# Will this change to a Trainium2 kernel pass its check?

The kernel runs 3 model parts in a row (fnetb, mingru, cerebras) on the 8 cores of one Trainium2 chip. It is written with Tile and Bass and kept as a source tree under src/, which a build step joins into one file. The check builds it, runs it in the instruction-level simulator with the race detector on, and compares the outputs with a reference. The source before the change passes.

## The change

~~~diff
--- a/src/common/exchange.py
+++ b/src/common/exchange.py
@@ -41,6 +41,8 @@
         self.cast.arrives(G.remote_dma_broadcast_local_sem_inc)
         arrived.arrives(16)
         if settle:
+            for k in range(1, 9):
+                G.wait_ge(arrived.sem, 2 * k)
             wait(G, *self.cast.now)
         c.pool.by(G.nop())
     def arms(self, send, landed=None):
--- a/src/plan.py
+++ b/src/plan.py
@@ -25,6 +25,6 @@
     first, y, o = [*up, *down, *keys(0, 2), *gates[:1]], sides[:3], sides[3:]
     rows = [*tables, *early_rows, lambda: load_rows(core), *(row for pair in zip(first, small) for row in pair), *first[len(small) :]]
     rows += [*gates[1:], *keys(2, 4), *y, *o, *keys(4, 7), *gated[:2], *early(0, 2), *keys(7, 10), *gated[2:], *gated_down, *early(2, 8)]
-    rows += [*keys(10, 16), *later(8, 13), *heads[:5], ("rows",), *heads[5:], *later(13, 16), *dense[:4], ("mix",), *dense[4:7], ("x",), *dense[7:]]
+    rows += [*keys(10, 16), *later(8, 13), *heads[:5], ("rows",), *heads[5:], *later(13, 16), *dense]
     core.stream.list(rows)
 
~~~

## Review

The diff adds eight waits on arrived.sem in steps of 2 inside the settle branch of src/common/exchange.py, and drops the "mix" and "x" markers from the stream list in src/plan.py. This look reads lines 1-75 of the exchange file: what are arrived, settle and self.cast, and who increments and waits on them?

~~~text
$ cat -n src/common/exchange.py | sed -n '1,75p'
1	from concourse.libnrt import PhysicalAddress
2	from concourse.replica_groups import get_dma_mask_from_physical, logical_to_physical_core_id
3	from src.common import blocks
4	from src.common.tick import Tick, wait
5	ARMS = 128
6	def route(arm, rank):
7	    there = PhysicalAddress.from_phys(logical_to_physical_core_id(arm.logical - arm.logical % 8 + rank))
8	    return dict(pid=there.pnc, routing_id=there.rid, dma_engine_mask=get_dma_mask_from_physical(arm.pa.phys, there.phys))
9	def engines(to):
10	    return bin(to["dma_engine_mask"]).count("1")
11	def share_out(arm, rank):
12	    to, narrow = route(arm, rank), min(route(arm, r)["dma_engine_mask"] for r in range(8))
13	    if to["dma_engine_mask"] != narrow:
14	        to["dma_engine_mask"] &= ~narrow
15	    assert engines(to) == 8, to
16	    return to
17	class Links:
18	    def __init__(self, core):
19	        tick = lambda name: Tick(core.tc, name, fresh=True)
20	        self.core = core
21	        self.sent, self.lent, self.cast, self.read = (tick(n) for n in ("sent", "lent", "cast", "read"))
22	        self.pair, self.shared = ([tick(f"{n}{e}") for e in range(4)] for n in ("pair", "shared"))
23	        self.ends, self.mix, self.x = (tick(n) for n in ("ends_in", "mix_in", "x_in"))
24	        self.hidden = [tick(f"hidden_in{n}") for n in range(3)]
25	        self.rows, self.stats, self.slices = (tick(n) for n in ("rows_in", "stats_in", "slices_in"))
26	        self.calm = {mark: tick(f"calm_{mark}") for mark in ("rows", "mix", "x")}
27	        self.hello = tick("hello")
28	        self.root = [tick(f"root{i}") for i in range(3)]
29	        self.reads = dict.fromkeys(range(8), 0)
30	        self.waited = dict.fromkeys(range(8), 0)
31	    def to_pair(self, arrived, read, theirs, mine):
32	        c = self.core
33	        for arm in c.POOL.switch_core_id(n=ARMS):
34	            c.POOL.remote_dma(theirs, mine, arrived.sem, read.sem, **route(arm, arm.logical % 8 ^ 1))
35	        arrived.arrives(16)
36	        read.arrives(16)
37	        return c.pool.by(c.POOL.nop())
38	    def gather(self, arrived, theirs, mine, settle=True):
39	        c, G = self.core, self.core.POOL
40	        G.remote_dma_broadcast_einops(theirs, mine, arrived.sem, self.cast.sem, repeat="R p f -> S p R f")
41	        self.cast.arrives(G.remote_dma_broadcast_local_sem_inc)
42	        arrived.arrives(16)
43	        if settle:
44	            wait(G, *self.cast.now)
45	        c.pool.by(G.nop())
46	    def arms(self, send, landed=None):
47	        c, after = self.core, dict(self.reads)
48	        for arm in c.POOL.switch_core_id(n=ARMS):
49	            rank = arm.logical % 8
50	            after[rank] = self.reads[rank] + send(arm, rank)
51	            if landed:
52	                if after[rank] > self.waited[rank]:
53	                    c.POOL.wait_ge(self.read.sem, after[rank])
54	                landed(rank)
55	        self.reads = after
56	        if landed:
57	            self.waited = dict(after)
58	        return c.pool.by(c.POOL.nop())
59	    def transfer(self, arm, rank, arrived, theirs, mine, by=route):
60	        to = by(arm, rank)
61	        self.core.POOL.remote_dma(theirs, mine, arrived.sem, self.read.sem, **to)
62	        return engines(to)
63	    def fan_out(self, arrived, theirs, mine, await_=(), calm=False):
64	        G, transfer = self.core.POOL, self.transfer
65	        def send(arm, rank):
66	            return sum(transfer(arm, r, arrived, theirs, mine(r), share_out) for r in range(8)) if rank == blocks.FIRST else 0
67	        def landed(rank):
68	            if calm and rank == blocks.FIRST:
69	                self.rise("rows")
70	            for tick in await_:
71	                G.wait_ge(tick.sem, 8)
72	        return self.arms(send, landed if await_ else None)
73	    def rise(self, mark):
74	        self.core.POOL.nop().then_inc(self.calm[mark].sem, 1)
75	    def calm_down(self, mark):
~~~

That showed gather sends a broadcast with arrived.sem and self.cast.sem, and Links holds ticks calm for rows, mix and x that rise increments at line 74. The markers dropped from src/plan.py carry those names. What do calm_down and the rest of the file do, and what waits on calm?

~~~text
$ cat -n src/common/exchange.py | sed -n '73,130p'
73	    def rise(self, mark):
74	        self.core.POOL.nop().then_inc(self.calm[mark].sem, 1)
75	    def calm_down(self, mark):
76	        self.arms(lambda arm, rank: 0, lambda rank: self.rise(mark) if rank else None)
77	    def to_root(self, i, theirs, mine):
78	        G, arrived = self.core.POOL, self.root[i]
79	        send = lambda arm, rank: self.transfer(arm, 0, arrived, theirs(rank), mine)
80	        return self.arms(send, lambda rank: G.wait_ge(arrived.sem, 96) if rank == 0 else None)
81	    def greet(self, after):
82	        c, t = self.core, self.core.mem["hello"]
83	        v = c.dve.by(c.DVE.memset(t[:, 0:8], 0.0))
84	        wait(c.POOL, c.dve, v)
85	        wait(c.POOL, *after)
86	        send = lambda arm, rank: self.transfer(arm, rank ^ 1, self.hello, t[:, 8:16], t[:, 0:8])
87	        def landed(rank):
88	            c.POOL.wait_ge(self.hello.sem, 16)
89	            if rank != blocks.FIRST:
90	                self.rise("rows")
91	            if rank == 0:
92	                self.rise("mix")
93	                self.rise("x")
94	        self.arms(send, landed)
95	        c.marks = {mark: (tick, tick.arrives(1)) for mark, tick in self.calm.items()}
96	        c.holds(c.dve, t)
97	        c.holds(c.pool, t)
~~~

Lines 73 to 74 of src/common/exchange.py raise calm by one, and greet at line 95 sets c.marks from the calm ticks. This look asks, over the whole of src, where gather, calm, rise, calm_down and the mix and x ticks are called, and which of these pass settle.

~~~text
$ grep -rnE 'gather\(|calm|rise\(|settle|links?\.(mix|x|ends|rows|hidden|stats|slices|cast)\b' src
src/schedule.py:132:    c.links.fan_out(c.links.rows, c.mem["row_in"][:], lambda r: of(keep[:], r))
src/schedule.py:136:    v = c.links.fan_out(c.links.stats, c.mem["stat_in"][:, 0:4], lambda r: of(stat, r), (c.links.rows, c.links.stats), calm=True)
src/schedule.py:137:    c.sliced = c.links.fan_out(c.links.slices, c.mem["x_slice"][:], lambda r: keep[:, 192 * (r % 4) : 192 * (r % 4) + 192], (c.links.slices,))
src/schedule.py:166:    c.links.calm_down("mix")
src/schedule.py:170:    c.links.calm_down("x")
src/common/exchange.py:26:        self.calm = {mark: tick(f"calm_{mark}") for mark in ("rows", "mix", "x")}
src/common/exchange.py:38:    def gather(self, arrived, theirs, mine, settle=True):
src/common/exchange.py:43:        if settle:
src/common/exchange.py:63:    def fan_out(self, arrived, theirs, mine, await_=(), calm=False):
src/common/exchange.py:68:            if calm and rank == blocks.FIRST:
src/common/exchange.py:69:                self.rise("rows")
src/common/exchange.py:73:    def rise(self, mark):
src/common/exchange.py:74:        self.core.POOL.nop().then_inc(self.calm[mark].sem, 1)
src/common/exchange.py:75:    def calm_down(self, mark):
src/common/exchange.py:76:        self.arms(lambda arm, rank: 0, lambda rank: self.rise(mark) if rank else None)
src/common/exchange.py:90:                self.rise("rows")
src/common/exchange.py:92:                self.rise("mix")
src/common/exchange.py:93:                self.rise("x")
src/common/exchange.py:95:        c.marks = {mark: (tick, tick.arrives(1)) for mark, tick in self.calm.items()}
src/mingru/carry.py:29:    c.links.gather(c.links.ends, mem["steps_t"][:], mem["step_t"][:])
src/mingru/carry.py:36:    wait(c.PE, *c.links.ends.now)
src/cerebras/mix.py:27:    c.links.gather(c.links.mix, mem["all_mix"][:], mem["mix_t"][:])
src/cerebras/widen.py:9:        wait(eng, *c.links.x.now)
src/cerebras/dense.py:24:        c.links.gather(c.links.hidden[n], theirs[:], mine, settle=n == 2)
src/cerebras/dense.py:35:        wait(c.PE, *c.links.hidden[n].now)
src/cerebras/out.py:11:    wait(c.PE, *c.links.mix.now)
src/cerebras/out.py:28:    c.links.gather(c.links.x, mem["all_x"][:], x[:])
~~~

The greps show gather called in src/mingru/carry.py:29, src/cerebras/mix.py:27, src/cerebras/dense.py:24 and src/cerebras/out.py:28, and c.marks set at src/common/exchange.py:95. Open hazards: a stuck or short wait on arrived.sem, a second increment source on it, and weight rows on shared queues no longer held by marks. What surrounds the first gather?

~~~text
$ cat -n src/mingru/carry.py | sed -n '1,60p'
1	from concourse import bass, mybir
2	from src.common import blocks
3	from src.common.blocks import FIRST
4	from src.common.tick import wait
5	A = mybir.AluOpType
6	assert FIRST == 2
7	def in_order(core, tile, width):
8	    half = core.rank % 2
9	    flat = tile[:].rearrange("p s c -> p (s c)")
10	    return flat[:, bass.ds(half * width, width)], flat[:, bass.ds((1 - half) * width, width)]
11	def join(core, v):
12	    c, V, step = core, core.DVE, core.mem["step"]
13	    first, second = in_order(c, c.mem["last"], 12)
14	    two = lambda ap: ap.rearrange("p (k f) -> p k f", k=2)
15	    wait(V, c.dve, v)
16	    v = c.dve.by(V.tensor_tensor(two(step[:]), two(first), second[:, 6:12].unsqueeze(1).broadcast_to([128, 2, 6]), op=A.mult))
17	    wait(V, c.dve, v)
18	    v = c.dve.by(V.tensor_tensor(step[:, 0:6], step[:, 0:6], second[:, 0:6], op=A.add))
19	    c.holds(c.dve, step, c.mem["last"])
20	    return v
21	def exchange(core, v):
22	    c, mem, bank = core, core.mem, core.bank[0]
23	    wait(c.PE, c.dve, v)
24	    w = c.pe.by(c.PE.transpose(bank[0:12, 0:128], mem["step"][:], mem["ident32"][:]))
25	    wait(c.DVE, c.pe, w)
26	    v = c.dve.by(c.DVE.tensor_copy(mem["step_t"][:], bank[0:12, 0:128]))
27	    c.cleared = c.dve.by(c.DVE.memset(mem["joined"][:], 0.0))
28	    wait(c.POOL, c.dve, v)
29	    c.links.gather(c.links.ends, mem["steps_t"][:], mem["step_t"][:])
30	    c.holds(c.pe, *c.names("step", "ident32"), bank)
31	    c.holds(c.dve, mem["step_t"])
32	    c.holds(c.pool, mem["step_t"])
33	def receive(core):
34	    c, mem, bank = core, core.mem, core.bank[0]
35	    wait(c.PE, c.dve, c.cleared)
36	    wait(c.PE, *c.links.ends.now)
37	    for r in range(FIRST, 8):
38	        ins = c.PE.transpose(bank[:, 12 * r : 12 * r + 12], mem["steps_t"][:, r, :], mem["ident32"][0:12, 0:12])
39	    c.holds(c.pe, mem["steps_t"], mem["ident32"], bank)
40	    return c.pe.by(ins)
41	def combine(core, received):
42	    c, V, out, joined = core, core.DVE, core.mem["carries"], core.mem["joined"]
43	    steps = c.bank[0][:, 12 * FIRST : 96].rearrange("p (g h k) -> p h k g", g=3, h=2)
44	    wait(V, c.pe, received)
45	    for k in (0, 1):
46	        to = joined[:, k, :].rearrange("p (h f g) -> p h f g", h=2, g=4)[:, :, :, 1:4]
47	        v = c.dve.by(V.tensor_copy(to, steps[:, :, 6 * k : 6 * k + 6]))
48	    wait(V, c.dve, v)
49	    v = c.dve.by(V.tensor_tensor_scan(out[:], joined[:, 1, :], joined[:, 0, :], 0.0, op0=A.mult, op1=A.add))
50	    wait(V, c.dve, v)
51	    entering = out[:, bass.ds(c.rank % 2 * 24 + blocks.of(c.rank) // 2, 6, step=4)]
52	    first, second = in_order(c, c.mem["carry"], 6)
53	    ends, _ = in_order(c, c.mem["last"], 12)
54	    V.tensor_copy(first, entering)
55	    v = c.dve.by(V.tensor_tensor(second, entering, ends[:, 6:12], op=A.mult))
56	    wait(V, c.dve, v)
57	    v = c.dve.by(V.tensor_tensor(second, second, ends[:, 0:6], op=A.add))
58	    c.holds(c.dve, out, joined, *c.names("carry", "last"), c.bank[0])
59	    return v
~~~

src/mingru/carry.py:29 and 36 show PE waits on the full count of ends while the added Pool waits ask for 2, 4 and so on of arrived.sem, which several peers may raise. Does the library contain a detector that judges a wait which different increments could satisfy, and in which file does it lie?

~~~text
$ grep -rnE 'semaphore race|[Ss]emaphore.{0,40}(race|ambig|order)|[Rr]ace.{0,30}semaphore|SemaphoreRace|sem_race' lib/concourse
(library or docs, not printed)
~~~

Yes: the matches point to lib/concourse/race_detector.pyi:42, where SemaphoreRace is declared, and to race_detector.py:11 which binds it. What does the stub say about when a wait is judged racy, in particular a wait at a value below the total that unordered increments from several peers reach?

~~~text
$ cat -n lib/concourse/race_detector.pyi | sed -n '1,80p'
(library or docs, not printed)
~~~

Lines 1-80 of the stub name the SemaphoreRace class and completion proofs carrying a value and remote DMA directions, but give no rule for intermediate values. Do the docs or their pages on semaphores say how a wait met by any of several unordered increments is treated?

~~~text
$ grep -rnE 'SemaphoreRace|semaphore race|(unordered|different|several|concurrent|ambiguous|which).{0,60}increment|increments?.{0,60}(unordered|different|several|concurrent|ambiguous|any order|which)|partial (count|wait)|intermediate' docs
(library or docs, not printed)
~~~

docs/trainium-docs/engines/05-dma-engines.md:152 was matched: for a DMA whose engines count to 16 on a semaphore, a partial count leaves open which bytes are there, and it takes the full 16 to show that all are. It states nothing of the detector. For the other hazard: where does src read the markers and c.marks, and what does the stream do with a marker that is absent?

~~~text
$ grep -rnE 'marks|\("(rows|mix|x)",\)|self\.list|def list|isinstance\(row|all_mix|all_x|row_in' src
src/schedule.py:132:    c.links.fan_out(c.links.rows, c.mem["row_in"][:], lambda r: of(keep[:], r))
src/schedule.py:138:    c.holds(c.pool, *c.names("keep", "row_in", "x_slice", "stat", "stat_in"))
src/common/core.py:19:        self.listed = [self.pe, self.act, self.dve, self.pool, self.first, self.early, self.small, self.late]
src/common/core.py:20:        self.listed += self.table + self.stream.ticks
src/common/core.py:23:        self.marks = {}
src/common/stream.py:27:    def list(self, rows):
src/common/stream.py:47:        if isinstance(row, Load):
src/common/stream.py:53:            if row[0] in c.marks:
src/common/stream.py:54:                wait(c.SP, *c.marks[row[0]])
src/common/stream.py:55:            return row[0] in c.marks
src/common/columns.py:11:    def list(self, tick, names):
src/common/exchange.py:95:        c.marks = {mark: (tick, tick.arrives(1)) for mark, tick in self.calm.items()}
src/plan.py:28:    rows += [*keys(10, 16), *later(8, 13), *heads[:5], ("rows",), *heads[5:], *later(13, 16), *dense[:4], ("mix",), *dense[4:7], ("x",), *dense[7:]]
src/cerebras/mix.py:27:    c.links.gather(c.links.mix, mem["all_mix"][:], mem["mix_t"][:])
src/cerebras/mix.py:28:    c.holds(c.pool, mem["mix_t"], mem["all_mix"])
src/cerebras/intake.py:6:    c, x = core, core.mem["row_in"]
src/cerebras/widen.py:7:    c, mem, x, rows = core, core.mem, core.mem["all_x"], core.mem["wide_rows"]
src/cerebras/plan.py:6:    "row_in": ("act", 16896, (64, 768), BF), "rows_in": ("act", 23040, (64, 768), BF), "stat_in": ("act", 39584, (64, 8), F32),
src/cerebras/plan.py:7:    "all_mix": ("act", 26112, (128, 8, 192), BF),
src/cerebras/plan.py:8:    "all_x": ("act", 18432, (128, 8, 102), F32), "x_sent": ("act", 29600, (128, 102), F32), "h_t": ("act", 3072, (128, 12, 64), BF), "q_t": ("act", 4608, (128, 192), BF),
src/cerebras/out.py:14:        lhsT = mem["all_mix"][:, 2 * g : 2 * g + 2, :].rearrange("p r (b h) -> p h (r b)", h=3)[:, i]
src/cerebras/out.py:18:    c.holds(c.pe, *c.names("ident", "x_slice", "ones", "o_bias", "all_mix"), c.bank[0])
src/cerebras/out.py:28:    c.links.gather(c.links.x, mem["all_x"][:], x[:])
src/cerebras/out.py:30:    c.holds(c.pool, x, mem["all_x"])
~~~

src/common/stream.py:53-55 shows SP waiting on a mark once it is set, and src/plan.py:28 holds the markers. This look asks how the stream issues loads, what else (rings, capacity, tile release) holds the dense loads, and whether something depends on the markers being present.

~~~text
$ cat -n src/common/stream.py | sed -n '1,75p'
1	from src.common.arena import REGION
2	from src.common.tick import Tick, wait, waits
3	UNIT, UNITS, DEPTH = 1536, REGION["ring"][1] // 1536, 6
4	RUN = 1536
5	PART = 2048
6	def cut(out, source):
7	    shape = out.shape
8	    n, d = (1, shape[1]) if len(shape) == 2 else shape[1:]
9	    run = RUN if 2 * d > RUN else None
10	    if len(shape) == 2:
11	        k = -(-2 * d // PART)
12	        return [(out[:, i * d // k : (i + 1) * d // k], source[:, i * d // k : (i + 1) * d // k], run) for i in range(k)]
13	    if run:
14	        return [(out[:, i, :], source[:, i, :], run) for i in range(n)]
15	    step = -(-n // -(-2 * n * d // PART))
16	    return [(out[:, i : min(i + step, n), :], source[:, i : min(i + step, n), :], None) for i in range(0, n, step)]
17	class Load:
18	    def __init__(self, name, source, shape, units, at):
19	        self.name, self.source, self.shape, self.units, self.at = name, source, shape, units, at
20	        self.tensor, self.landed, self.freed = None, [], None
21	class Stream:
22	    def __init__(self, core):
23	        self.core, self.ticks = core, [Tick(core.tc, f"load{i}") for i in range(DEPTH)]
24	        self.rows, self.loads, self.by_name, self.next, self.head, self.issued = [], [], {}, 0, 0, 0
25	        self.flown, self.depth = [], DEPTH
26	        self.placed = []
27	    def list(self, rows):
28	        for row in rows:
29	            if callable(row) or len(row) != 4:
30	                self.rows.append(row)
31	                continue
32	            name, source, shape, units = row
33	            if self.head % UNITS + units > UNITS:
34	                self.head += UNITS - self.head % UNITS
35	            load = Load(name, source, shape, units, self.head)
36	            self.head += units
37	            self.rows.append(load)
38	            self.loads.append(load)
39	            self.by_name[name] = load
40	    def limit(self, depth):
41	        return lambda: setattr(self, "depth", depth)
42	    def pump(self):
43	        while self.next < len(self.rows) and self.write(self.rows[self.next]):
44	            self.next += 1
45	    def write(self, row):
46	        c = self.core
47	        if isinstance(row, Load):
48	            return self.ring_load(row)
49	        if callable(row):
50	            row()
51	            return True
52	        if len(row) == 1:
53	            if row[0] in c.marks:
54	                wait(c.SP, *c.marks[row[0]])
55	            return row[0] in c.marks
56	        if row[4] not in c.free:
57	            return False
58	        self.placed += self.fly(row[3], row[1], row[2], c.free[row[4]])
59	        return True
60	    def fly(self, out, source, tensor, free):
61	        c, raised = self.core, []
62	        for to, piece, run in cut(out, source):
63	            tick = self.ticks[len(self.flown) % DEPTH]
64	            if len(self.flown) >= self.depth:
65	                wait(c.SP, *self.flown[-self.depth])
66	            waits(c.SP, free)
67	            self.flown.append((tick, tick.by(c.SP.dma_start(out=to, in_=piece, max_dma_last_dim=run), 16)))
68	            raised.append(self.flown[-1])
69	            c.holds(tick, tensor)
70	        return raised
71	    def ring_load(self, load):
72	        c, i = self.core, self.issued
73	        over = [x for x in self.loads[:i] if x.at < load.at + load.units - UNITS and x.at + x.units > load.at - UNITS]
74	        if any(x.freed is None for x in over):
75	            return False
~~~

src/common/stream.py:52-55 shows a marker makes SP wait on its mark, and stops the pump at that row while the mark is not set; lines 64-68 and 73-75 still guard load depth, free tiles and ring slots. The stub left the rule on partial counts open. Do the Python sources of the library describe when an intermediate wait counts as racing?

~~~text
$ grep -rnE '(racy|race detector|[Rr]ace).{0,80}(wait|increment|semaphore)|(wait|semaphore).{0,80}(racy|race detector)|wait.{0,60}(satisf|met by|ambiguous)' lib/concourse
(library or docs, not printed)
~~~

The grep pointed to lib/concourse/kernels/custom_comms/ring_one_core_per_chip_plan.py:418-421, which lists conditions on waits and staging semaphores, and to integration.py:438 on detector rejections. Does the passage at line 418 state which increments a wait may be met by, and thus decide waits at 2 to 14?

~~~text
$ cat -n lib/concourse/kernels/custom_comms/ring_one_core_per_chip_plan.py | sed -n '406,450p'
(library or docs, not printed)
~~~

The passage asks, for the pooled receive and staging semaphores of that schedule, that whatever step i+pool adds comes after the wait that used up step i there; it does not treat partial waits in general. gather at src/common/exchange.py:40 raises arrived.sem on receivers. How much does each sender's broadcast add there, and are senders ordered?

~~~text
$ grep -rnE 'remote_dma_broadcast_local_sem_inc|broadcast.{0,80}(increment|remote_sem|\+ ?[0-9]+)|remote_sem.{0,60}(increment|by [0-9]+|by two)|each (sender|peer|core).{0,60}(increment|remote_sem)' lib/concourse/bass.py
(nothing)
~~~

The last grep matched nothing in lib/concourse/bass.py, so those lines did not show how much each sender adds or whether senders are ordered. That stays open, as do the detector's rule for partial waits, a possible self-wait of Pool, and the unread part of the ring loads. Does the check treat the partial waits as a semaphore race?

## Verdict

1. Change: gather with settle makes Pool wait for arrived.sem at 2, 4, ... 16 before the self.cast wait. src/plan.py drops the "mix" and "x" markers.
2. Before: Pool waited on self.cast (exchange.py:43-44). On ends.now, PE waits (carry.py:36); gather records 16 arrivals (exchange.py:42), so the reader asks for the full count.
3. Now: the broadcast carries "S p R f" (exchange.py:40); 8 senders and 16 counts likely mean 2 each. Nothing read orders the senders. Waits at 2 to 14 can be met by whichever senders come first, so different increments meet the same wait. The docs (05-dma-engines.md:152) say of a DMA counted to 16 that a partial count leaves open which bytes are there; they do not speak of the detector at that place. The detector's exact rule was not visible; this weighs most and likely fires as a semaphore race.
4. Deadlock: each Pool sends (line 40) before it waits, so peers' sends are not behind these waits within one gather. Order against other Pool work was not traced in full, open but light.
5. Markers: stream.py:52-55 adds an SP wait, and stops the pump while the mark is not set. Reuse is guarded by free tiles (56-57, 66), depth (64-65) and ring slots (73-75); the rest of ring_load was not read. The mix and x calm increments then have no marker in the list, while "rows" keeps its own; whether the build objects was not read. Open, weighed as unlikely.

Forecast: semaphore race.

## The check

~~~text
tile_stack_fnetb_mingru_cerebras.py: 51 modules, 1692 lines
E   concourse.bass_interp.WorkerRaceCondition: Worker process crashed during simulation: 1 (exit code 1), 2 (exit code 1), 3 (exit code 1), 4 (exit code 1), 5 (exit code 1), 6 (exit code 1), 7 (exit code 1), 8 (exit code 1)
E   Worker 1 raised bass_rust.SemaphoreRace: Pool (I-3576) waits for semaphore $134 ends_in >= 2, which can be met by core 2 (I-3570) (incremented it to 2) and also by core 0 (I-3570) (incremented it to 6): on hardware the wait may pass after either.
E   (The other workers' errors are in this exception's `raised`, and on stderr.)
1 failed
~~~

## Finding the cause

The check answered that it is a semaphore race: ends_in >= 2 can be met by core 2 or by core 0, which raised it to 6. A question left open was what each sender adds. Which partial waits and increments do the other workers' messages in check.log name?

~~~text
$ grep -rnE 'SemaphoreRace|waits for semaphore|can be met|Deadlock|waiting for Sem' check.log
31:bass_rust.SemaphoreRace: core 2 (I-3570) increments semaphore 134:ends_in from 2 to 4 and is ordered neither after Pool (I-3576)'s wait for it >= 2 nor after core 5 (I-3570) (incremented it to 2), which that wait counted: on hardware it may land first and be what that wait saw instead.
47:bass_rust.SemaphoreRace: core 5 (I-3570) increments semaphore 134:ends_in from 2 to 4 and is ordered neither after Pool (I-3576)'s wait for it >= 2 nor after core 2 (I-3570) (incremented it to 2), which that wait counted: on hardware it may land first and be what that wait saw instead.
61:bass_rust.SemaphoreRace: Pool (I-3576) waits for semaphore $134 ends_in >= 2, which can be met by core 2 (I-3570) (incremented it to 2) and also by core 0 (I-3570) (incremented it to 6): on hardware the wait may pass after either.
77:bass_rust.SemaphoreRace: core 2 (I-3570) increments semaphore 134:ends_in from 2 to 4 and is ordered neither after Pool (I-3576)'s wait for it >= 2 nor after core 7 (I-3570) (incremented it to 2), which that wait counted: on hardware it may land first and be what that wait saw instead.
93:bass_rust.SemaphoreRace: core 2 (I-3570) increments semaphore 134:ends_in from 2 to 4 and is ordered neither after Pool (I-3576)'s wait for it >= 2 nor after core 3 (I-3570) (incremented it to 2), which that wait counted: on hardware it may land first and be what that wait saw instead.
109:bass_rust.SemaphoreRace: core 2 (I-3570) increments semaphore 134:ends_in from 2 to 4 and is ordered neither after Pool (I-3576)'s wait for it >= 2 nor after core 6 (I-3570) (incremented it to 2), which that wait counted: on hardware it may land first and be what that wait saw instead.
123:bass_rust.SemaphoreRace: Pool (I-3576) waits for semaphore $134 ends_in >= 2, which can be met by core 2 (I-3570) (incremented it to 2) and also by core 1 (I-3570) (incremented it to 8): on hardware the wait may pass after either.
139:bass_rust.SemaphoreRace: core 2 (I-3570) increments semaphore 134:ends_in from 2 to 4 and is ordered neither after Pool (I-3576)'s wait for it >= 2 nor after core 4 (I-3570) (incremented it to 2), which that wait counted: on hardware it may land first and be what that wait saw instead.
154:E   Worker 1 raised bass_rust.SemaphoreRace: Pool (I-3576) waits for semaphore $134 ends_in >= 2, which can be met by core 2 (I-3570) (incremented it to 2) and also by core 0 (I-3570) (incremented it to 6): on hardware the wait may pass after either.
~~~

The message names ends_in, the tick made at src/common/exchange.py:23 and passed at src/mingru/carry.py:29. Here the senders' broadcasts are not ordered, so a single wait needs a count that every sender reaches together. What do arrives, now and wait do in src/common/tick.py, and is the full count 16 the one that now returns?

~~~text
$ cat -n src/common/tick.py | sed -n '1,60p'
1	class Tick:
2	    def __init__(self, tc, name, fresh=False):
3	        self.sem = tc.alloc_semaphore(name, fresh=fresh)
4	        self.name, self.n, self.base, self.seen = name, 0, 0, {}
5	    def by(self, ins, k=1):
6	        ins.then_inc(self.sem, k)
7	        self.n += k
8	        return self.n
9	    def arrives(self, k):
10	        self.n += k
11	        return self.n
12	    @property
13	    def now(self):
14	        return self, self.n
15	def wait(eng, tick, value):
16	    if value > max(tick.base, tick.seen.get(id(eng), 0)):
17	        eng.wait_ge(tick.sem, value - tick.base)
18	        tick.seen[id(eng)] = value
19	def waits(eng, pairs):
20	    for tick, value in pairs:
21	        wait(eng, tick, value)
~~~

check.log shows ends_in going from 2 to 4 by core 2, so a sender adds 2, and to 8 by core 1; src/common/tick.py:9-18 makes now the recorded total, and wait asks for it less base. The unread tail of ring_load bears on the removed markers. What guards a dense load's ring slot there?

~~~text
$ cat -n src/common/stream.py | sed -n '71,125p'
71	    def ring_load(self, load):
72	        c, i = self.core, self.issued
73	        over = [x for x in self.loads[:i] if x.at < load.at + load.units - UNITS and x.at + x.units > load.at - UNITS]
74	        if any(x.freed is None for x in over):
75	            return False
76	        load.tensor = c.mem.place(load.name, "ring", load.at % UNITS * UNIT, load.shape)
77	        load.landed = self.fly(load.tensor[:], load.source, load.tensor, [(c.pe, max(x.freed for x in over))] if over else [])
78	        self.issued += 1
79	        return True
80	    def use(self, *names):
81	        loads, last = [self.by_name[name] for name in names], {}
82	        for load in loads:
83	            assert load.tensor is not None, f"{load.name} has not been issued: its place is still taken"
84	            for tick, n in load.landed:
85	                last[tick.name] = max(last.get(tick.name, (tick, 0)), (tick, n), key=lambda pair: pair[1])
86	        waits(self.core.PE, last.values())
87	        return [load.tensor for load in loads] if len(names) > 1 else loads[0].tensor
88	    def free(self, *names):
89	        for name in names:
90	            load = self.by_name[name]
91	            load.freed = self.core.pe.n
92	            self.core.holds(self.core.pe, load.tensor)
~~~

The ring_load tail makes a load that reuses a ring slot wait for PE's freed count. The markers that were dropped are mix and x. Where does the schedule pump the stream around these calls, and does anything else rest on the "mix" and "x" ticks?

~~~text
$ cat -n src/schedule.py | sed -n '118,178p'
118	    counts = gated.up(c, mem["xt0"], ready)
119	    c.stream.pump()
120	    product = lambda s: out.product(c, s, "md", 8, lambda f: (c.dve, counts[f // 2, s]))
121	    sums.send(c, 3, product(1))
122	    product(0)
123	    c.keys.flip("adadad")
124	def hand_over(c):
125	    summed = sums.receive(c, 3)
126	    a, d = sums.copy(c, 0, c.mem["keep"], [n for _, n in summed])
127	    wait(c.POOL, c.act, a)
128	    wait(c.POOL, c.dve, d)
129	    keep = c.mem["keep"]
130	    c.stream.pump()
131	    of = lambda t, r: t[64 * (r % 2) : 64 * (r % 2) + 64]
132	    c.links.fan_out(c.links.rows, c.mem["row_in"][:], lambda r: of(keep[:], r))
133	    counted = norm.stats(c, [keep[:, 0:384], keep[:, 384:768]], cerebras.EPS, True, [(c.act, a), (c.dve, d)])
134	    wait(c.POOL, c.dve, counted)
135	    stat = c.mem["stat"][:, 0:4]
136	    v = c.links.fan_out(c.links.stats, c.mem["stat_in"][:, 0:4], lambda r: of(stat, r), (c.links.rows, c.links.stats), calm=True)
137	    c.sliced = c.links.fan_out(c.links.slices, c.mem["x_slice"][:], lambda r: keep[:, 192 * (r % 4) : 192 * (r % 4) + 192], (c.links.slices,))
138	    c.holds(c.pool, *c.names("keep", "row_in", "x_slice", "stat", "stat_in"))
139	    c.holds(c.dve, keep)
140	    return v
141	def attention(c, arrived):
142	    mem = c.mem
143	    send_rows(c, 1)
144	    c.stream.pump()
145	    c.keys.flip("aaaaaaadadad")
146	    assert c.keys.n == BANKS
147	    c.stream.pump()
148	    normalized = intake.normalize(c, arrived)
149	    warm(c, 24)
150	    ready = intake.flip(c, normalized)
151	    warm(c, 12)
152	    q, k = heads.query_and_key(c, ready)
153	    preload(c, F.Exp)
154	    multiplied = scores.multiply(c, q, k)
155	    scored = scores.cached(c, c.keys, q)
156	    new = scores.new(c, multiplied)
157	    c.stream.pump()
158	    d, a, spread = weights.rows(c, scored, new)
159	    v = heads.value(c)
160	    ready = weights.columns(c, d, a)
161	    mix.new(c, spread, v)
162	    mixed = mix.cached(c, ready)
163	    preload(c, F.Gelu_apprx_tanh)
164	    mix.exchange(c, mixed)
165	    c.holds(c.pool, *c.parts[0][1:3])
166	    c.links.calm_down("mix")
167	def dense_part(c):
168	    output.exchange(c, output.project(c))
169	    c.holds(c.pool, c.parts[0][3], *c.parts[1])
170	    c.links.calm_down("x")
171	    c.stream.pump()
172	    warm(c, 90)
173	    ready = widen.flip(c, widen.normalize(c))
174	    warm(c, 20)
175	    dense.up(c, ready)
176	    warm(c, 24)
177	    last.finish(c, dense.down(c), c.last)
~~~

ring_load at src/common/stream.py:73-77 still holds each ring slot by PE's freed count, so the removed markers take no slot guard away; src/schedule.py:166 and 170 still raise the calm ticks. The race lies in the partial waits alone so far. Does one wait at the recorded total cure it and let the kernel pass?

SemaphoreRace names Pool's wait for ends_in >= 2. It comes from the added loop in gather of src/common/exchange.py, called at src/mingru/carry.py:29, where Pool waits for arrived.sem at 2, 4 and on to 16. In check.log core 2 takes ends_in from 0 to 2 or from 2 to 4, and core 0 to 6, so a sender adds 2. The broadcasts of the senders are not ordered with each other, so the wait at 2 can be met by core 2 or by core 0. Only the total, 16 as recorded at line 42 (8 senders times 2), is reached the same way in every order. The plan change played no part in this message.

~~~diff
--- a/src/common/exchange.py
+++ b/src/common/exchange.py
@@ -41,8 +41,7 @@
         self.cast.arrives(G.remote_dma_broadcast_local_sem_inc)
         arrived.arrives(16)
         if settle:
-            for k in range(1, 9):
-                G.wait_ge(arrived.sem, 2 * k)
+            wait(G, *arrived.now)
             wait(G, *self.cast.now)
         c.pool.by(G.nop())
     def arms(self, send, landed=None):
~~~

The kernel likely passes. Pool waits once for the recorded 16 that needs all eight senders, then for the cast count as before, and the stream stays without the two markers. The remaining risk is a fault further on that the first race hid.

~~~text
tile_stack_fnetb_mingru_cerebras.py: 51 modules, 1691 lines
Relative error of output 0 in the simulator: 3.646e-03
Relative error of output 1 in the simulator: 6.453e-03
Relative error of output 2 in the simulator: 7.481e-03
1 passed
~~~

## Why

The loop added to gather in src/common/exchange.py made Pool wait for arrived.sem at 2, 4 and on to 16. In the call at src/mingru/carry.py:29 that semaphore is ends_in, and worker 1's SemaphoreRace says that Pool's wait for 2 can be met by core 2 (incrementing it to 2) and also by core 0 (incrementing it to 6). With one wait on arrived.now, recorded as 16, in place of the loop, the kernel passed while the mix and x markers were still absent from src/plan.py; so the partial waits caused this failure. The messages name ends_in >= 2 alone and do not show how the later waits or the other gathers would have fared.

In these runs, a wait for ends_in at a partial count failed where unordered increments from different cores could meet it, while waiting for its recorded total held.

Read before the verdict: src/common/exchange.py:1-75, src/common/exchange.py:73-130, src/mingru/carry.py:1-60, lib/concourse/race_detector.pyi:1-80, src/common/stream.py:1-75, lib/concourse/kernels/custom_comms/ring_one_core_per_chip_plan.py:406-450.
